# Will this change to a Trainium2 kernel pass its check?

The kernel runs 4 model parts in a row (deberta, fastc, griffin, zamba) on the 8 cores of one Trainium2 chip. It is written with Tile and Bass and kept as a source tree under src/, which a build step joins into one file. The check builds it, runs it in the instruction-level simulator with the race detector on, and compares the outputs with a reference. The source before the change passes.

## The change

~~~diff
--- a/src/common/rms.py
+++ b/src/common/rms.py
@@ -1,15 +1,20 @@
 from src.common.arena import Span
 from src.common.kit import AF, ALU, BF, F32
-def spans(prefix, n, first, last, factors=1):
-    return [Span(f"{prefix}_sq", 2 * n, first, last, copies=2), Span(f"{prefix}_ss", 4 * n, first, last),
+def spans(prefix, n, first, last, factors=1, wide=1):
+    return [Span(f"{prefix}_sq", 2 * n * wide, first, last, copies=2), Span(f"{prefix}_ss", 4 * n, first, last),
             Span(f"{prefix}_rms", 4 * n // 128, first, last), Span(f"{prefix}_rd", 512, first, last, copies=2), Span(f"{prefix}_rb", 4 * n, first, last, copies=factors)]
 def own_squares(k, prefix, bank, tiles):
-    n = tiles[0].shape[1]
-    ps = k.ps(bank, [128, n], F32)
+    n = sum(t.shape[-1] for t in tiles) if len(tiles[0].shape) == 3 else tiles[0].shape[1]
+    ps, at = k.ps(bank, [128, n], F32), 0
     for i, t in enumerate(tiles):
-        sq = k.sb(f"{prefix}_sq", [128, n], BF)
+        sq = k.sb(f"{prefix}_sq", list(t.shape), BF)
         k.nc.scalar.activation(out=sq[:], in_=t, func=AF.Square)
-        k.nc.tensor.matmul(ps[:1], lhsT=k["ones"][:, 0:1], rhs=sq[:], start=i == 0, stop=i == len(tiles) - 1)
+        if len(t.shape) == 3:
+            for j in range(t.shape[1]):
+                k.nc.tensor.matmul(ps[:1, at : at + t.shape[2]], lhsT=k["ones"][:, 0:1], rhs=sq[:, j, :], start=j == 0, stop=j == t.shape[1] - 1)
+            at += t.shape[2]
+        else:
+            k.nc.tensor.matmul(ps[:1], lhsT=k["ones"][:, 0:1], rhs=sq[:], start=i == 0, stop=i == len(tiles) - 1)
     row = k.sb(f"{prefix}_ss", [1, n], F32)
     k.nc.vector.tensor_copy(out=row[:], in_=ps[:1])
     return row
--- a/src/schedule.py
+++ b/src/schedule.py
@@ -103,14 +103,23 @@
     z_output.expect(k, y2, y3)
     k.stream.advance("z.proj", k["z_h"][0:1, 0, 0:16])
     z_inproj.residual(k)
+    z_ssd.split_run(k)
     z_inproj.convolution(k)
-    z_ssd.prepare(k)
+    k.table(AF.Exp)
+    z_ssd.token_columns(k)
+    z_ssd.spreads(k)
+    z_ssd.products(k)
+    z_ssd.scaled_values(k)
+    k.sb("z_fade", [128, 3, 4, 128])
+    z_inproj.gates(k, lambda h: z_ssd.fade(k, h))
+    z_ssd.links(k, 0, 1)
+    mgs = [z_ssd.mix(k, 0)]
+    z_ssd.links(k, 1, 3)
+    mgs.append(z_ssd.mix(k, 1))
     k.window.deliver(g_mlp.rows(k)[:])
-    z_inproj.gate(k)
     export.store(k, 2, y2)
-    z_ssd.run(k)
     z_output.residual_rows(k)
-    z_output.squares(k)
+    z_output.squares(k, [m[:] for m in mgs])
     z_output.project(k, lambda: z_output.norm_factors(k))
     k.window.deliver(z_output.finish(k)[:], 1)
     export.store(k, 3, y3)
--- a/src/zamba/inproj.py
+++ b/src/zamba/inproj.py
@@ -28,12 +28,21 @@
     for i in range(TILES):
         ps = sums[i] if i in sums else product(k, banks, CH + i * 128, 128)
         nc.vector.tensor_tensor(out=u[:, i, PAD : PAD + TOKENS], in0=ps[:], in1=rb[:], op=ALU.mult)
-def gate(k):
-    nc, gz, banks = k.nc, k.sb("z_gz", [128, HEADS, TOKENS]), Banks(k, [2, 3])
-    for i in range(HEADS):
-        t = k.sb("z_t", [128, TOKENS], F32)
-        nc.vector.tensor_tensor(out=t[:], in0=product(k, banks, i * 128, 128)[:], in1=k["z_rb"][:], op=ALU.mult)
-        nc.scalar.activation(out=gz[:, i, :], in_=t[:], func=AF.Silu)
+def gate(k, h):
+    nc, gz, gzo = k.nc, k["z_gz"], k["z_gzo"]
+    t, th = k.sb("z_t", [128, 2, 128], F32), k.sb("z_th", [128, 2, 128], F32)
+    ps = product(k, k["z_gate_banks"], h * 128, 128)
+    nc.vector.scalar_tensor_tensor(out=t[:], in0=ps[:].rearrange("p (a t) -> p a t", a=2), scalar=0.5, in1=k["z_rb"][:].rearrange("p (a t) -> p a t", a=2), op0=ALU.mult, op1=ALU.mult)
+    nc.scalar.activation(out=th[:], in_=t[:], func=AF.Tanh)
+    nc.vector.scalar_tensor_tensor(out=gz[:, :, h, :], in0=th[:], scalar=1.0, in1=t[:], op0=ALU.add, op1=ALU.mult)
+    nc.scalar.activation(out=gzo[:, :, h, :], in_=gz[:, :, h, :], func=AF.Copy, scale=k["z_cols_"].at("g_o", h))
+def gates(k, between):
+    k.t["z_gate_banks"] = Banks(k, [4, 5])
+    k.sb("z_gz", [128, 2, HEADS, 128], F32)
+    k.sb("z_gzo", [128, 2, HEADS, 128], F32)
+    for h in range(HEADS):
+        gate(k, h)
+        between(h)
 def steps(k, ps, rb):
     nc, cols = k.nc, k["z_cols_"]
     dt, da, run = (k.sb("z_dt", [HEADS, TOKENS], F32) for _ in range(3))
--- a/src/zamba/inputs.py
+++ b/src/zamba/inputs.py
@@ -4,6 +4,7 @@
 from src.common.stream import Bundle
 from src.zamba.config import CH, COLS, HEADS, KB, STATE, TAPS, TILES, TOKENS
 from src.zamba.plan import columns
+from src.zamba.ssd import ROWS
 FAR = -1.0e30
 def load(k):
     k.t["z_cols_"] = cols = columns(k)
@@ -17,17 +18,19 @@
     tiny.start()
 def patterns(k):
     nc = k.nc
-    mask = k.sb("z_mask", [128, 384])
+    mask = k.sb("z_mask", [128, 128])
     nc.gpsimd.memset(mask[:], 0.0)
-    for lo, n in ((0, 256), (256, 128)):
-        nc.gpsimd.affine_select(out=mask[:, lo : lo + n], in_=mask[:, lo : lo + n], pattern=[[1, n]], compare_op=ALU.is_ge, fill=FAR, base=0, channel_multiplier=-1)
-    sel = k.sb("z_sel", [HEADS, HEADS, 128], F32)
-    nc.gpsimd.memset(sel[:], 1.0)
-    nc.gpsimd.affine_select(out=sel[:], in_=sel[:], pattern=[[-1, HEADS], [0, 128]], compare_op=ALU.is_equal, fill=0.0, base=0, channel_multiplier=1)
+    nc.gpsimd.affine_select(out=mask[:], in_=mask[:], pattern=[[1, 128]], compare_op=ALU.is_ge, fill=FAR, base=0, channel_multiplier=-1)
+    sel = k.sb("z_sel", [ROWS, HEADS, 128])
+    nc.gpsimd.memset(sel[:], 0.0)
+    for q in range(0, ROWS, 32):
+        nc.gpsimd.tensor_copy(out=sel[q : q + HEADS], in_=k["ident"][:HEADS, :HEADS].unsqueeze(2).broadcast_to([HEADS, HEADS, 128]))
+    nc.gpsimd.memset(k.sb("z_run3", [ROWS, TOKENS])[:], 0.0)
     nc.gpsimd.memset(k.sb("z_one", [HEADS, TOKENS], F32)[:], 1.0)
 def build(k):
     nc, cols = k.nc, k["z_cols_"]
     nc.vector.tensor_copy(out=k.sb("z_skip", [128, HEADS], F32)[:], in_=k["z_skip16"][:])
+    diagonals(k, k.sb("z_dskip", [128, HEADS, 128])[:], 128, lambda h: k["z_skip"][:, h : h + 1])
     gains(k, "z_gains", 2 * KB, lambda i: cols.at("g_a", i))
     diag = k.sb("z_diag", [128, TILES, TAPS, 128])
     for i in range(TILES):
--- a/src/zamba/output.py
+++ b/src/zamba/output.py
@@ -1,28 +1,30 @@
 from src.common import rms, warm
 from src.common.kit import ALU, BF, F32
 from src.zamba.config import D, EPS, HEADS, INNER, TOKENS
+from src.zamba.ssd import SENDS
 TT, OWN, CORES = TOKENS // 128, D // 8, 8
 def expect(k, *roots):
-    k.t["z_everys"] = [k.sb("z_every", [128, CORES, TOKENS]) for _ in range(HEADS)]
-    k.open(*roots, **{f"mo{h}": every[:] for h, every in enumerate(k["z_everys"])}, ss=k.sb("zo_ss8", [8, TOKENS], F32)[:])
+    k.t["z_everys"] = [k.sb(f"z_every{i}", [128, CORES, (hi - lo) * 128]) for i, (_, lo, hi) in enumerate(SENDS)]
+    k.open(*roots, **{f"mo{i}": every[:] for i, every in enumerate(k["z_everys"])}, ss=k.sb("zo_ss8", [8, TOKENS], F32)[:])
 def residual_rows(k):
     ps, x = k.ps(6, [128, TT, OWN], BF), k.sb("z_xrows", [128, TT, OWN])
     for t in range(TT):
         for j in range(2):
             k.nc.tensor.transpose(ps[:, t, j * 128 : (j + 1) * 128], k["z_x"][:, j, t * 128 : (t + 1) * 128], k["ident"][:])
     k.nc.vector.tensor_copy(out=x[:], in_=ps[:])
-def squares(k):
-    k.window.post("ss", rms.own_squares(k, "zo", 6, [m[:] for m in k["z_mgs"]])[:], repeat="R p t -> S (R p) t")
+def squares(k, mgs):
+    k.window.post("ss", rms.own_squares(k, "zo", 6, mgs)[:], repeat="R p t -> S (R p) t")
 def project(k, before_last):
     w = k.stream.get("z_wo")
+    k.t["z_sums"] = sums = [k.ps(t, [128, OWN], F32) for t in range(TT)]
     warm.keep(k, 4, 8)
-    k.t["z_sums"] = sums = [k.ps(t, [128, OWN], F32) for t in range(TT)]
-    for h, every in enumerate(k["z_everys"]):
-        if h == HEADS - 1:
+    for i, (t, lo, hi) in enumerate(SENDS):
+        if i == len(SENDS) - 1:
             before_last()
-        for t, ps in enumerate(sums):
-            for r in range(CORES):
-                k.nc.tensor.matmul(ps[:], lhsT=every[:, r, t * 128 : (t + 1) * 128], rhs=w[:, HEADS * r + h, :], start=h == r == 0, stop=h == HEADS - 1 and r == CORES - 1)
+        for r in range(CORES):
+            for h in range(lo, hi):
+                nth = k["z_everys"][i][:, r, (h - lo) * 128 : (h - lo + 1) * 128]
+                k.nc.tensor.matmul(sums[t][:], lhsT=nth, rhs=w[:, HEADS * r + h, :], start=h == r == 0, stop=r == CORES - 1 and h == HEADS - 1)
 def norm_factors(k):
     k.t["z_rstd"] = rms.factors(k, "zo", 7, k["zo_ss8"], INNER, EPS)
 def finish(k):
--- a/src/zamba/plan.py
+++ b/src/zamba/plan.py
@@ -9,16 +9,16 @@
     s = Span
     out = [
         s("z_h", KB * ROW, "g.in", "z.ssd"), s("z_ss8", 2 * ROW, "g.in", "z.proj"), s("z_x", 2 * ROW, "z.proj", "z.out"), s("z_wf", KB * COLS * 2, "g.in", "z.ssd"), s("z_gains", 2 * KB * 256, "f.qkv", "z.ssd"),
-        s("z_diag", TAPS * TILES * 256, "f.qkv", "z.conv"), s("z_mask", 384 * 2, "d.end", "z.ssd"), s("z_sel", HEADS * 512, "d.end", "z.ssd"), s("z_one", 4 * TOKENS, "d.end", "z.ssd"),
-        s("z_negA", 4, "f.qkv", "z.ssd"), s("z_skip", 4 * HEADS, "f.qkv", "z.ssd"), s("z_dtw", 2 * KB * HEADS * 2, "d.mlp", "z.in"), s("z_skip16", 2 * HEADS, "d.in", "f.qkv"),
-        s("z_gz", HEADS * ROW, "z.conv", "z.ssd"), s("z_t", 2 * ROW, "z.conv", copies=3), s("z_u", TILES * (TOKENS + PAD + 1) * 2, "z.proj", "z.conv"),
+        s("z_diag", TAPS * TILES * 256, "f.qkv", "z.conv"), s("z_mask", 256, "d.end", "z.ssd"), s("z_sel", HEADS * 256, "d.end", "z.ssd"), s("z_run3", ROW, "d.end", "z.ssd"), s("z_dskip", HEADS * 256, "f.qkv", "z.ssd"), s("z_one", 4 * TOKENS, "d.end", "z.ssd"),
+        s("z_negA", 4, "f.qkv", "z.ssd"), s("z_skip", 4 * HEADS, "f.qkv"), s("z_dtw", 2 * KB * HEADS * 2, "d.mlp", "z.in"), s("z_skip16", 2 * HEADS, "d.in", "f.qkv"),
+        s("z_gz", 2 * HEADS * ROW, "z.conv", "z.ssd"), s("z_gzo", 2 * HEADS * ROW, "z.conv", "z.ssd"), s("z_t", 2 * ROW, "z.conv", copies=3), s("z_th", 2 * ROW, "z.conv", copies=3), s("z_rest", 2 * ROW, "z.conv"), s("z_mid", ROW, "z.conv"), s("z_u", TILES * (TOKENS + PAD + 1) * 2, "z.proj", "z.conv"),
         s("z_uc", TILES * ROW, "z.conv", "z.ssd"), s("z_dt", 2 * ROW, "z.proj", "z.ssd", copies=3), s("z_run", 64, "z.conv", "z.ssd"),
-        s("z_G", 384 * 2, "z.ssd"), s("z_fade", 384 * 2, "z.ssd", copies=4), s("z_link", 384 * 2, "z.ssd", copies=2),
-        s("z_vd", 2 * HEADS * 256, "z.ssd"), s("z_mg", 2 * ROW, "z.ssd", copies=8), s("z_mo", ROW, "z.ssd", "z.out", copies=HEADS),
-        s("z_every", 8 * ROW, "z.proj", "z.out", copies=HEADS), s("z_xrows", 2 * ROW, "z.ssd", "z.end"), s("y3", 2 * ROW, "z.end"), s("y3_all", 2 * D * 2, "g.end", "z.end"), s("zo_ss8", 2 * ROW, "z.proj", "z.end"),
+        s("z_G", 384 * 2, "z.conv", "z.ssd"), s("z_fade", HEADS * 384 * 2, "z.conv", "z.ssd"), s("z_link", HEADS * 384 * 2, "z.conv", "z.ssd"),
+        s("z_vd", 2 * HEADS * 256, "z.conv", "z.ssd"), s("z_mg", HEADS * 512, "z.ssd", copies=2), s("z_mo", HEADS * 256, "z.ssd", "z.out", copies=2),
+        s("z_every0", 16 * ROW, "z.proj", "z.out"), s("z_every1", 8 * ROW, "z.proj", "z.out"), s("z_every2", 8 * ROW, "z.proj", "z.out"), s("z_xrows", 2 * ROW, "z.ssd", "z.end"), s("y3", 2 * ROW, "z.end"), s("y3_all", 2 * D * 2, "g.end", "z.end"), s("zo_ss8", 2 * ROW, "z.proj", "z.end"),
     ]
     out += Columns.spans("z_cols", 16 + TAPS * TILES + HEADS + 2, "d.in", "d.out", "z.end")
-    return out + rms.spans("z", TOKENS, "g.end", "z.ssd") + rms.spans("zo", TOKENS, "z.ssd", "z.end")
+    return out + rms.spans("z", TOKENS, "g.end", "z.ssd") + rms.spans("zo", TOKENS, "z.ssd", "z.end", wide=2)
 def columns(k):
     def v(name):
         return k.ins["zamba_" + name]
--- a/src/zamba/ssd.py
+++ b/src/zamba/ssd.py
@@ -1,8 +1,9 @@
-from src.common import warm
 from src.common.arena import Banks
 from src.common.kit import AF, ALU, BF, F32
 from src.zamba.config import HEADS, HD, TOKENS
 BLOCKS = ((0, 0, 256), (1, 256, 128))
+ROWS = 96
+SENDS = ((0, 0, HEADS), (1, 0, HEADS // 2), (1, HEADS // 2, HEADS))
 def token_columns(k):
     dt, run = k["z_dts"]
     ps, cols = k.ps(3, [128, 2, 2 * HEADS], F32), k.sb("z_run", [128, 2, 2 * HEADS], F32)
@@ -11,55 +12,59 @@
             k.nc.tensor.transpose(ps[:, b, i * HEADS : (i + 1) * HEADS], t[:, b * 128 : (b + 1) * 128], k["ident32"][:HEADS, :HEADS])
     k.nc.vector.tensor_scalar(out=cols[:, :, :HEADS], in0=ps[:, :, :HEADS], scalar1=-1.0, scalar2=None, op0=ALU.mult)
     k.nc.vector.tensor_copy(out=cols[:, :, HEADS:], in_=ps[:, :, HEADS:])
-    return cols
-def scaled_values(k, cols):
-    banks, vd = Banks(k, [4, 5]), k.sb("z_vd", [128, 2, HEADS, HD])
+    k.t["z_cols3"] = cols
+def split_run(k):
+    pool, run, rows = k.nc.gpsimd, k["z_dts"][1], k["z_run3"]
+    rest, mid = k.sb("z_rest", [HEADS, TOKENS], F32), k.sb("z_mid", [HEADS, TOKENS])
+    pool.tensor_copy(out=rows[:HEADS], in_=run[:])
+    pool.tensor_tensor(out=rest[:], in0=run[:], in1=rows[:HEADS], op=ALU.subtract)
+    pool.tensor_copy(out=mid[:], in_=rest[:])
+    pool.tensor_copy(out=rows[32 : 32 + HEADS], in_=mid[:])
+    pool.tensor_tensor(out=rows[64 : 64 + HEADS], in0=rest[:], in1=mid[:], op=ALU.subtract)
+def spreads(k):
+    nc, k.t["z_spreads"] = k.nc, []
+    for h, bank in enumerate((0, 1, 6, 7)):
+        ps = k.ps(bank, [128, 384], F32)
+        for b, lo, n in BLOCKS:
+            nc.tensor.matmul(ps[:, lo : lo + n], lhsT=k["z_sel"][:, h, :], rhs=k["z_run3"][:, TOKENS - n :], start=b == 0, stop=False, skip_group_check=True)
+        for b, lo, n in BLOCKS:
+            nc.tensor.matmul(ps[:, lo : lo + 128], lhsT=k["ident"][:], rhs=k["z_mask"][:], start=False, stop=b == 1, skip_group_check=True)
+        k["z_spreads"].append(ps)
+def scaled_values(k):
+    banks, vd, cols = Banks(k, [4, 5]), k.sb("z_vd", [128, 2, HEADS, HD]), k["z_cols3"]
     for b in range(2):
         ps = banks.take([128, HEADS, HD], BF)
         for h in range(HEADS):
             k.nc.tensor.transpose(ps[:, h, :], k["z_uc"][:, h, b * 128 : (b + 1) * 128], k["ident"][:])
         for h in range(HEADS):
             k.nc.vector.tensor_scalar(out=vd[:, b, h, :], in0=ps[:, h, :], scalar1=cols[:, b, HEADS + h : HEADS + h + 1], scalar2=None, op0=ALU.mult)
-    return vd
-def prepare(k):
-    nc, run = k.nc, k["z_dts"][1]
-    k.t["z_cols3"], k.t["z_spreads"] = token_columns(k), []
-    for h, bank in enumerate((0, 1, 6, 7)):
-        ps = k.ps(bank, [128, 384], F32)
-        for b, lo, n in BLOCKS:
-            nc.tensor.matmul(ps[:, lo : lo + n], lhsT=k["z_sel"][:, h, :], rhs=run[:, TOKENS - n :], start=b == 0, stop=False, skip_group_check=True)
-        nc.tensor.matmul(ps[:], lhsT=k["ident"][:], rhs=k["z_mask"][:], start=False, stop=True, skip_group_check=True)
-        k["z_spreads"].append(ps)
-def fades(k, cols):
-    out = []
-    for h, ps in enumerate(k["z_spreads"]):
-        fade = k.sb("z_fade", [128, 384])
-        for b, lo, n in BLOCKS:
-            k.nc.scalar.activation(out=fade[:, lo : lo + n], in_=ps[:, lo : lo + n], func=AF.Exp, bias=cols[:, b, h : h + 1], scale=1.0)
-        out.append(fade)
-    return out
-def run(k):
-    nc, uc, cols = k.nc, k["z_uc"], k["z_cols3"]
-    put, get = uc[:, HEADS, :], uc[:, HEADS + 1, :]
+def products(k):
+    put, get = k["z_uc"][:, HEADS, :], k["z_uc"][:, HEADS + 1, :]
     ps, G = k.ps(2, [128, 384], F32), k.sb("z_G", [128, 384])
     for b, lo, n in BLOCKS:
-        nc.tensor.matmul(ps[:, lo : lo + n], lhsT=put[:, b * 128 : (b + 1) * 128], rhs=get[:, TOKENS - n :], start=True, stop=True)
-    nc.vector.tensor_copy(out=G[:], in_=ps[:])
-    vd = scaled_values(k, cols)
-    fade = fades(k, cols)
-    mixes = Banks(k, [2, 3])
-    k.t["z_mgs"] = []
+        k.nc.tensor.matmul(ps[:, lo : lo + n], lhsT=put[:, b * 128 : (b + 1) * 128], rhs=get[:, TOKENS - n :], start=True, stop=True)
+    k.nc.vector.tensor_copy(out=G[:], in_=ps[:])
+def fade(k, h):
+    out, ps, cols = k["z_fade"], k["z_spreads"][h], k["z_cols3"]
+    k.nc.scalar.activation(out=out[:, 0:2, h, :], in_=ps[:, :256].rearrange("p (b t) -> p b t", b=2), func=AF.Exp, bias=cols[:, 0, h : h + 1], scale=1.0)
+    k.nc.scalar.activation(out=out[:, 2, h, :], in_=ps[:, 256:], func=AF.Exp, bias=cols[:, 1, h : h + 1], scale=1.0)
+def links(k, first, last):
+    link = k.t.get("z_link") or k.sb("z_link", [128, 3, HEADS, 128])
+    n = last - first
+    G = k["z_G"][:, first * 128 : last * 128].rearrange("p (b t) -> p b t", b=n).unsqueeze(2).broadcast_to([128, n, HEADS, 128])
+    k.nc.vector.tensor_tensor(out=link[:, first:last], in0=k["z_fade"][:, first:last], in1=G, op=ALU.mult)
+def mix(k, t):
+    nc, vd, link = k.nc, k["z_vd"], k["z_link"]
+    ps = k.ps((2, 3)[t], [128, HEADS, 128], F32)
     for h in range(HEADS):
-        link = k.sb("z_link", [128, 384])
-        nc.vector.tensor_tensor(out=link[:], in0=fade[h][:], in1=G[:], op=ALU.mult)
-        warm.keep(k, 4, 4)
-        ps = mixes.take([128, TOKENS], F32)
-        for b, lo, n in BLOCKS:
-            nc.tensor.matmul(ps[:, TOKENS - n :], lhsT=vd[:, b, h, :], rhs=link[:, lo : lo + n], start=b == 0, stop=b == 1)
-        t, mg, mo = k.sb("z_mg", [128, TOKENS], F32), k.sb("z_mg", [128, TOKENS], F32), k.sb("z_mo", [128, TOKENS])
-        nc.vector.scalar_tensor_tensor(out=t[:], in0=uc[:, h, :], scalar=k["z_skip"][:, h : h + 1], in1=ps[:], op0=ALU.mult, op1=ALU.add)
-        nc.vector.tensor_tensor(out=mg[:], in0=t[:], in1=k["z_gz"][:, h, :], op=ALU.mult)
-        nc.scalar.activation(out=mo[:], in_=mg[:], func=AF.Copy, scale=k["z_cols_"].at("g_o", h))
-        k.window.post(f"mo{h}", mo[:], repeat="R p t -> S p R t")
-        k["z_mgs"].append(mg)
+        pairs = [(vd[:, b, h, :], link[:, b + t, h, :]) for b in range(t + 1)] + [(k["z_dskip"][:, h, :], k["z_uc"][:, h, t * 128 : (t + 1) * 128])]
+        for i, (lhsT, rhs) in enumerate(pairs):
+            nc.tensor.matmul(ps[:, h, :], lhsT=lhsT, rhs=rhs, start=i == 0, stop=i == len(pairs) - 1)
+    mo, mg = k.sb("z_mo", [128, HEADS, 128]), k.sb("z_mg", [128, HEADS, 128], F32)
+    for i, (tile, lo, hi) in enumerate(SENDS):
+        if tile == t:
+            nc.vector.tensor_tensor(out=mo[:, lo:hi], in0=ps[:, lo:hi], in1=k["z_gzo"][:, t, lo:hi, :], op=ALU.mult)
+            k.window.post(f"mo{i}", mo[:, lo:hi].rearrange("p h t -> p (h t)"), repeat="R p t -> S p R t")
+    nc.vector.tensor_tensor(out=mg[:], in0=ps[:], in1=k["z_gz"][:, t], op=ALU.mult)
+    return mg
 
~~~

## Review

Which files make up src/, so that the memory planner, the window posts and the stream code that the change leans on can be located?

~~~text
$ wc -l src/*
     1 src/NAME
   206 src/build.py
    65 src/common/arena.py
    44 src/common/columns.py
    21 src/common/consts.py
    22 src/common/counts.py
    36 src/common/exchange.py
    17 src/common/export.py
    26 src/common/fold.py
    35 src/common/kit.py
    21 src/common/matmul.py
    42 src/common/mlp.py
    45 src/common/norms.py
    21 src/common/pipeline.py
    32 src/common/rms.py
    64 src/common/softmax.py
    52 src/common/stream.py
     8 src/common/taps.py
    34 src/common/vectors.py
    12 src/common/warm.py
    35 src/deberta/attention.py
    14 src/deberta/config.py
    51 src/deberta/inputs.py
    21 src/deberta/mlp.py
    27 src/deberta/output.py
    39 src/deberta/plan.py
    33 src/deberta/qkv.py
    29 src/fastc/attention.py
     8 src/fastc/config.py
    42 src/fastc/conv.py
    21 src/fastc/ffn.py
    52 src/fastc/inputs.py
     8 src/fastc/output.py
    57 src/fastc/plan.py
    53 src/fastc/qkv.py
    10 src/fastc/tail.py
    16 src/griffin/channels.py
    13 src/griffin/config.py
    50 src/griffin/inproj.py
    25 src/griffin/inputs.py
    56 src/griffin/mlp.py
    14 src/griffin/output.py
    58 src/griffin/plan.py
    49 src/griffin/recurrent.py
     9 src/main.py
   132 src/schedule.py
    13 src/zamba/config.py
    51 src/zamba/inproj.py
    45 src/zamba/inputs.py
    32 src/zamba/output.py
    40 src/zamba/plan.py
    64 src/zamba/ssd.py
  1971 total
~~~

The listing names src/common/arena.py with 65 lines. How does arena.py place spans, give out copies and hand out PSUM banks?

~~~text
$ cat -n src/common/arena.py | sed -n '1,65p'
1	import random
2	from concourse import bass
3	SBUF_BYTES = 192 * 1024
4	BANK_BYTES = 2048
5	BANKS = 8
6	ALIGN = 32
7	TRIES = 400
8	class Span:
9	    def __init__(self, name, nbytes, first, last=None, copies=1):
10	        self.name, self.first, self.last, self.copies = name, first, last or first, copies
11	        self.nbytes = -(-nbytes // ALIGN) * ALIGN
12	def lay_out(spans, stages):
13	    at = {s: i for i, s in enumerate(stages)}
14	    named = {}
15	    for s in spans:
16	        one = named.setdefault(s.name, (s.nbytes, s.copies, []))
17	        assert one[:2] == (s.nbytes, s.copies) and at[s.first] <= at[s.last], s.name
18	        one[2].append((at[s.first], at[s.last]))
19	    def size(item):
20	        return item[1][0] * item[1][1]
21	    def life(item):
22	        return sum(b - a + 1 for a, b in item[1][2])
23	    seed = random.Random(1)
24	    for _ in range(TRIES):
25	        by_size, by_life, noise = seed.uniform(0.5, 2.5), seed.uniform(0, 3), seed.uniform(0, 1)
26	        order = sorted(named.items(), key=lambda x: -(size(x) ** by_size) * life(x) ** by_life * seed.uniform(1 - noise / 2, 1 + noise))
27	        plan, peak = place(order)
28	        if peak <= SBUF_BYTES:
29	            return plan
30	    use = [sum(size(item) for item in named.items() if any(a <= i <= b for a, b in item[1][2])) // 1024 for i in range(len(stages))]
31	    raise AssertionError(f"no plan fits: KB used by stage are {dict(zip(stages, use))}")
32	def place(items):
33	    placed, plan = [], {}
34	    for name, (nbytes, copies, lives) in items:
35	        size = nbytes * copies
36	        busy = sorted((o, o + n) for o, n, other in placed if any(x <= b and a <= y for a, b in lives for x, y in other))
37	        off = 0
38	        for lo, hi in busy:
39	            if off + size <= lo:
40	                break
41	            off = max(off, hi)
42	        placed.append((off, size, lives))
43	        plan[name] = (off, nbytes, copies)
44	    return plan, max(o + n for o, n, _ in placed)
45	class Arena:
46	    def __init__(self, tc, stack, spans, stages):
47	        self.plan = lay_out(spans, stages)
48	        self.turn = {}
49	        self.sbuf = stack.enter_context(tc.tile_pool(name="arena", bufs=1))
50	        self.psum = stack.enter_context(tc.tile_pool(name="banks", bufs=1, space=bass.MemoryType.PSUM))
51	    def sb(self, name, shape, dtype):
52	        off, nbytes, copies = self.plan[name]
53	        i = self.turn.get(name, 0)
54	        self.turn[name] = i + 1
55	        return self.sbuf.tile(shape, dtype, name=f"{name}_{i}", tag=f"{name}_{i}", offset=off + nbytes * (i % copies))
56	    def ps(self, bank, shape, dtype):
57	        i = self.turn["bank"] = self.turn.get("bank", 0) + 1
58	        return self.psum.tile(shape, dtype, name=f"ps{i}", tag=f"ps{i}", offset=bank * BANK_BYTES)
59	class Banks:
60	    def __init__(self, kit, banks, width=1):
61	        self.kit, self.banks, self.width, self.i = kit, banks, width, 0
62	    def take(self, shape, dtype):
63	        bank = self.banks[self.i % len(self.banks)]
64	        self.i += 1
65	        return self.kit.ps(bank, shape, dtype)
~~~

The arena gives every span name one fixed byte range for all its stage intervals, tiles rotate through copies, and a bank is its fixed 2048 bytes. The change posts the heads before the delivery of g_mlp.rows. How do post, deliver and close in the window of exchange.py count and wait?

~~~text
$ cat -n src/common/exchange.py | sed -n '1,36p'
1	from concourse import mybir
2	from concourse.libnrt import PhysicalAddress, get_dma_mask_from_physical, logical_to_physical_core_id
3	CORES = 8
4	GROUPS = [list(range(CORES))]
5	ROOT_ENGINES = 4
6	def route_to_root(arm):
7	    rank = arm.logical % CORES
8	    root = logical_to_physical_core_id(arm.logical - rank, arm.node_id_4, trn_type="TRN2")
9	    free = get_dma_mask_from_physical(arm.pa.phys, root)
10	    usable = [e for e in range(16) if free >> e & 1]
11	    first = rank * ROOT_ENGINES
12	    mask = sum(1 << usable[(first + i) % len(usable)] for i in range(ROOT_ENGINES))
13	    return rank, PhysicalAddress.from_phys(root), mask
14	class Part:
15	    def __init__(self, buf, place, src=None):
16	        self.buf, self.place, self.src = buf, place, src
17	class Window:
18	    def __init__(self, kit, dsts, roots=()):
19	        self.kit, self.dsts, self.roots = kit, dsts, roots
20	        outs = [*dsts.values()] + [root.buf for root in roots]
21	        self.block = kit.tc.collective(replica_groups=GROUPS, shared_outs=outs, sems=len(outs))
22	        self.cc = self.block.__enter__()
23	        self.sems = dict(zip([*dsts, *range(len(roots))], self.cc.sems))
24	    def post(self, name, src, **pattern):
25	        cc, dst, sem = self.cc, self.dsts[name], self.sems[name]
26	        inc = cc.remote_dma_broadcast_einops(dst, src, remote_sem=sem, **pattern)
27	        cc.wait_inc(sem, inc, acquire=[dst])
28	    def deliver(self, src, i=0):
29	        cc, root, sem = self.cc, self.roots[i], self.sems[i]
30	        for arm in self.kit.tc.SwitchCoreId([mybir.EngineType.Pool]):
31	            rank, pa, mask = route_to_root(arm)
32	            cc.remote_dma(root.place(rank), src, remote_sem=sem, pid=pa.pnc, routing_id=pa.rid, dma_engine_mask=mask)
33	            if rank == 0:
34	                cc.wait_inc(sem, CORES * ROOT_ENGINES, acquire=[root.buf])
35	    def close(self):
36	        self.block.__exit__(None, None, None)
~~~

Each dst has its own semaphore, so mo0, mo1, mo2 and ss do not share counts. Which source files define the remote broadcast and wait_inc?

~~~text
$ grep -rnE 'def (remote_dma|remote_dma_broadcast_einops|wait_inc|collective|_release|acquire)|remote_dma_broadcast_einops' lib/concourse
(library or docs, not printed)
~~~

Lines 727 and 952 of tile.py define wait_inc and remote_dma_broadcast_einops. The rows delivery now follows both mixes. Which spans of the griffin plan end in z.conv or z.ssd, and which does g_mlp.rows touch?

~~~text
$ grep -rnE 'z\.(conv|ssd|proj|out|end|in)"|STAGES =|def rows' src
src/griffin/config.py:10:STAGES = ["g.in", "g.proj", "g.gate", "g.scan", "g.out", "g.mlp", "g.down", "g.end"]
src/griffin/mlp.py:51:def rows(k):
src/griffin/plan.py:18:        s("g_x1", 2 * ROW, "g.out", "z.out"), s("g_x1g", HROW, "g.out", "g.mlp", copies=2), s("g_hall", KD * HROW, "g.in", "g.end", copies=2),
src/griffin/plan.py:19:        s("g_ss8", 2 * HROW, "g.in", "g.end", copies=2), s("g_every0", 16 * HROW, "g.in", "z.proj", copies=2), s("g_every1", 8 * HROW, "g.in", "z.proj", copies=2),
src/griffin/plan.py:21:        s("g_hid0", 2 * HROW, "g.mlp", "z.in", copies=2), s("g_hid1", HROW, "g.mlp", "z.proj", copies=2), s("g_y", 2 * HROW, "g.end", "z.proj", copies=2), s("y2T", ROW, "g.end", "z.out"), s("g_rows", ROW, "z.conv", "z.out"),
src/griffin/plan.py:25:    return out + rms.spans("g", HALF, "g.out", "z.proj", 2)
src/griffin/plan.py:57:        whole("g_down", [128, FF // 128, 128], tiles("w_mdown"), "f.qkv", "z.proj"),
src/deberta/config.py:9:STAGES = ["d.in", "d.qkv", "d.attn", "d.out", "d.mlp", "d.end"]
src/schedule.py:37:STAGES = D_STAGES + F_STAGES + G_STAGES + Z_STAGES
src/schedule.py:104:    k.stream.advance("z.proj", k["z_h"][0:1, 0, 0:16])
src/common/export.py:3:def rows(k, index, n, f):
src/common/columns.py:37:def rows_of(ap, width=128):
src/fastc/config.py:6:STAGES = ["f.ffn1", "f.qkv", "f.attn", "f.out", "f.conv", "f.ffn2", "f.end"]
src/zamba/config.py:10:STAGES = ["z.in", "z.proj", "z.conv", "z.ssd", "z.out", "z.end"]
src/zamba/plan.py:11:        s("z_h", KB * ROW, "g.in", "z.ssd"), s("z_ss8", 2 * ROW, "g.in", "z.proj"), s("z_x", 2 * ROW, "z.proj", "z.out"), s("z_wf", KB * COLS * 2, "g.in", "z.ssd"), s("z_gains", 2 * KB * 256, "f.qkv", "z.ssd"),
src/zamba/plan.py:12:        s("z_diag", TAPS * TILES * 256, "f.qkv", "z.conv"), s("z_mask", 384 * 2, "d.end", "z.ssd"), s("z_sel", HEADS * 512, "d.end", "z.ssd"), s("z_one", 4 * TOKENS, "d.end", "z.ssd"),
src/zamba/plan.py:13:        s("z_negA", 4, "f.qkv", "z.ssd"), s("z_skip", 4 * HEADS, "f.qkv", "z.ssd"), s("z_dtw", 2 * KB * HEADS * 2, "d.mlp", "z.in"), s("z_skip16", 2 * HEADS, "d.in", "f.qkv"),
src/zamba/plan.py:14:        s("z_gz", HEADS * ROW, "z.conv", "z.ssd"), s("z_t", 2 * ROW, "z.conv", copies=3), s("z_u", TILES * (TOKENS + PAD + 1) * 2, "z.proj", "z.conv"),
src/zamba/plan.py:15:        s("z_uc", TILES * ROW, "z.conv", "z.ssd"), s("z_dt", 2 * ROW, "z.proj", "z.ssd", copies=3), s("z_run", 64, "z.conv", "z.ssd"),
src/zamba/plan.py:16:        s("z_G", 384 * 2, "z.ssd"), s("z_fade", 384 * 2, "z.ssd", copies=4), s("z_link", 384 * 2, "z.ssd", copies=2),
src/zamba/plan.py:17:        s("z_vd", 2 * HEADS * 256, "z.ssd"), s("z_mg", 2 * ROW, "z.ssd", copies=8), s("z_mo", ROW, "z.ssd", "z.out", copies=HEADS),
src/zamba/plan.py:18:        s("z_every", 8 * ROW, "z.proj", "z.out", copies=HEADS), s("z_xrows", 2 * ROW, "z.ssd", "z.end"), s("y3", 2 * ROW, "z.end"), s("y3_all", 2 * D * 2, "g.end", "z.end"), s("zo_ss8", 2 * ROW, "z.proj", "z.end"),
src/zamba/plan.py:20:    out += Columns.spans("z_cols", 16 + TAPS * TILES + HEADS + 2, "d.in", "d.out", "z.end")
src/zamba/plan.py:21:    return out + rms.spans("z", TOKENS, "g.end", "z.ssd") + rms.spans("zo", TOKENS, "z.ssd", "z.end")
src/zamba/plan.py:36:        Load("z_v", [128, 2 * KB, CH], [((every,) * 3, u[:, :, ds(k.rank("sync") * CH, CH)])], "f.out", "z.in"),
src/zamba/plan.py:37:        Load("z_z", [128, 2 * KB, CH], [((every,) * 3, z)], "f.out", "z.ssd"),
src/zamba/plan.py:38:        Load("z_pg", [128, 2 * KB, 2 * STATE], pg, "f.out", "z.in"),
src/zamba/plan.py:40:    return out + [Load("z_wo", [128, INNER // 128, D // 8], [((every,) * 3, tiles("w_o"))], "z.proj", "z.out")]
~~~

What does griffin/mlp.py do in rows and finish, with which banks and tiles?

~~~text
$ cat -n src/griffin/mlp.py | sed -n '1,56p'
1	from src.common import rms
2	from src.common.arena import Banks
3	from src.common.kit import AF, ALU, BF, F32
4	from src.common.matmul import accumulate
5	from src.griffin.config import D, EPS, HALF, HID, KD, MH, TOKENS
6	PARTS = ((0, 1), (2,))
7	F_BANK, S_BANK = 6, 7
8	class Hidden:
9	    def __init__(self, k, half, banks):
10	        self.k, self.half, self.banks, self.ps, self.gl = k, half, banks, {}, {}
11	        self.parts = [k.sb(f"g_hid{p}", [128, len(units), HALF]) for p, units in enumerate(PARTS)]
12	    def product(self, m, up):
13	        k, at = self.k, m * 128 + up * HID
14	        ps = self.ps[m, up] = self.banks.take([128, HALF], F32)
15	        accumulate(k.nc, ps[:], [(k.stream.get("g_gu")[:, f, at : at + 128], k[f"g_hall{self.half}"][:, f, :]) for f in range(KD)])
16	    def gate(self, m):
17	        k, t = self.k, self.k.sb("g_t", [128, HALF], F32)
18	        gl = self.gl[m] = k.sb("g_gl", [128, HALF], F32)
19	        k.nc.vector.tensor_tensor(out=t[:], in0=self.ps[m, 0][:], in1=self.rb[:], op=ALU.mult)
20	        k.nc.scalar.activation(out=gl[:], in_=t[:], func=AF.Gelu_apprx_tanh)
21	    def unit(self, m):
22	        p = next(p for p, units in enumerate(PARTS) if m in units)
23	        self.k.nc.vector.tensor_tensor(out=self.parts[p][:, m - PARTS[p][0], :], in0=self.ps[m, 1][:], in1=self.gl[m][:], op=ALU.mult)
24	        if m == PARTS[p][-1]:
25	            self.k.window.post(f"hid{self.half}{p}", self.parts[p][:].rearrange("p m t -> p (m t)"), repeat="R p t -> S p R t")
26	    def first(self):
27	        k = self.k
28	        self.product(0, 0)
29	        r = rms.factors(k, "g", F_BANK, k[f"g_ss{self.half}"], D, EPS)
30	        self.product(0, 1)
31	        self.product(1, 0)
32	        self.rb = k.t[f"g_rb{self.half}"] = rms.spread(k, "g", S_BANK, r)
33	        self.product(1, 1)
34	        self.gate(0)
35	        self.gate(1)
36	        self.unit(0)
37	        self.unit(1)
38	    def last(self):
39	        self.product(2, 0)
40	        self.product(2, 1)
41	        self.gate(2)
42	        self.unit(2)
43	def finish(k, half):
44	    w, here = k.stream.get("g_down"), slice(half * HALF, (half + 1) * HALF)
45	    y2T = k["y2T"] if half else k.sb("y2T", [128, TOKENS])
46	    ps, y, every = k.ps(4 + half, [128, HALF], F32), k.sb("g_y", [128, HALF], F32), k[f"g_everys{half}"]
47	    pairs = [(w[:, MH * r + m, :], every[p][:, r, i * HALF : (i + 1) * HALF]) for p, units in enumerate(PARTS) for i, m in enumerate(units) for r in range(8)]
48	    accumulate(k.nc, ps[:], pairs)
49	    k.nc.vector.tensor_tensor(out=y[:], in0=ps[:], in1=k[f"g_rb{half}"][:], op=ALU.mult)
50	    k.nc.vector.tensor_tensor(out=y2T[:, here], in0=y[:], in1=k["g_x1"][:, here], op=ALU.add)
51	def rows(k):
52	    ps, out = k.ps(2, [128, 4, 128], BF), k.sb("g_rows", [128, 4, 128])
53	    for a in range(4):
54	        k.nc.tensor.transpose(ps[:, a, :], k["y2T"][:, a * 128 : (a + 1) * 128], k["ident"][:])
55	    k.nc.vector.tensor_copy(out=out[:], in_=ps[:])
56	    return out
~~~

g_mlp.rows uses bank 2 and reads y2T, whose span like that of g_rows ends at z.out, so the later delivery reads live bytes. The wait of a post is at line 727 of tile.py, as the earlier grep showed. Does it block Pool at the point of wait_inc?

~~~text
$ cat -n lib/concourse/tile.py | sed -n '725,804p'
(library or docs, not printed)
~~~

tile.py lines 745 to 754 showed that on a slot of the block (not a kept semaphore) and without block_collective the wait marker itself executes nothing, so Pool does not block at the marker. In mix(1) the tile z_mo is posted in part and then written further; the lines read did not show when a send's source counts as read. Which lines of tile.py document a send's source being overwritten?

~~~text
$ grep -rnE '(overwrit|writes? of|rewrit|reus)[a-z ]*(the |its |a |their )*(source|in_ap)|source[s]? (is|are|may|must|can) |sends? (has|have) read|exact_deps' lib/concourse/tile.py
(library or docs, not printed)
~~~

In tile.py line 666 belongs to the rules for sends with local_sem. What do lines 604 to 683 say of a source in use?

~~~text
$ cat -n lib/concourse/tile.py | sed -n '604,683p'
(library or docs, not printed)
~~~

tile.py lines 632 to 636 showed that a send without local_sem gets one of Tile's few completion semaphores. In spreads, columns 0 to 255 now get no stop=True. Do the chip and library pages state whether data are readable before stop and what start=False does beside a started region of one bank?

~~~text
$ grep -rnE 'skip_group_check|stop=(True|False)|pending.zero|no stop|without (a )?stop' docs
(library or docs, not printed)
~~~

Line 113 says stop has no effect on hardware but closes a simulator group; line 169 states that the simulator's group check allows one open group for each bank and quadrant, and line 226 how two groups can share one. What do lines 154 to 176 of 02-psum.md say of reads of an open group and of skipped checks?

~~~text
$ cat -n docs/trainium-docs/memories/02-psum.md | sed -n '154,176p'
(library or docs, not printed)
~~~

Lines 166 to 171 show that a skipped matmul opens no group and that start=True clears only bits, so the missing stop and the successive groups in mix are allowed. A remaining hazard is room and sizes in the arena. What values do HEADS, KB, CH, TOKENS and STATE have in the zamba config, against the new spans?

~~~text
$ cat -n src/zamba/config.py | sed -n '1,13p'
1	TOKENS, D, BLOCK, INNER, STATE = 256, 2048, 1024, 4096, 128
2	HEADS, HD = 4, 128
3	CH = HEADS * HD
4	KB = BLOCK // 128
5	TILES = HEADS + 2
6	COLS = 2 * CH + 2 * STATE + HEADS
7	FT = D // 128
8	TAPS, PAD = 4, 3
9	EPS = 1e-5
10	STAGES = ["z.in", "z.proj", "z.conv", "z.ssd", "z.out", "z.end"]
11	ALL = ("core_a", "core_b", "hbm")
12	SPEC = {f"zamba_{m}": (None, ALL) for m in ("w_z", "w_dt", "w_o")}
13	SPEC |= {f"zamba_{v}": (ALL,) for v in ("dt_bias", "a_log", "skip", "g_o")}
~~~

The config gives HEADS 4, KB 8, TOKENS 256. Whether lay_out finds a plan for the new spans stays open. Does the changed kernel build and match the reference?

## Verdict

1. The change splits run into bf16 parts on Pool, computes the gate's Silu by Tanh, batches heads per 128-token tile, and sends three mo buffers before the y2 rows.
2. Sends: exchange.py lines 21 to 27 give every destination its own semaphore. tile.py lines 745 to 754 say that the marker of wait_inc on a slot (not a kept semaphore) without block_collective itself executes nothing, so Pool does not stop at it. The rows read y2T, whose span ends at z.out.
3. Source z_mo: post mo1 reads heads 0 and 1, then DVE writes heads 2 and 3, which are other bytes; by tile.py lines 632 to 636 a send without local_sem gets one of Tile's few completion semaphores.
4. 02-psum.md lines 166 to 169 say that start=True clears bits of the bank and skipped matmuls open no group. In mix each head's group closes before the next starts; the spreads start once per bank. Columns 0 to 255 without stop are harmless.
5. Values: link blocks 0, 1 and 2 match BLOCKS, 0.5x(1+tanh(0.5x)) equals Silu, and the SENDS order agrees with the z_wo index.
6. Open: whether lay_out in arena.py finds a plan with the larger z.conv spans, and the truth value of a tile in links. Both likely hold; the heaviest risk is the plan.

Forecast: passes.

## The check

~~~text
tile_stack_deberta_fastc_griffin_zamba.py: 49 modules, 1827 lines
Relative error of output 0 in the simulator: 3.490e-03
Relative error of output 1 in the simulator: 4.742e-03
Relative error of output 2 in the simulator: 7.218e-03
Relative error of output 3 in the simulator: 8.224e-03
1 passed
~~~

## What the pass rests on

The check passed with output 3 at a relative error of 8.224e-03, so the plan fits; the use in links does not by itself test the truth value of the tile, since a second z_link would hold the blocks that mix(1) reads. The spread tiles in banks 0, 1, 6 and 7 live until the fades between the gates. Does a gate bank shared with a live spread stop the kernel?

The banks 4 and 5 of the gates keep them clear of the spread tiles, which spreads places in banks 0, 1, 6 and 7. The fade of head h is emitted after the gate of head h. With banks 6 and 7, the product of head 0 would need the slot of the spread of head 2, whose reader, the fade of head 2, stands behind the Tanh of head 0 on the scalar queue. The product then waits for a release that itself waits for the product, so Tile's scheduler should find a cycle at the build.

~~~diff
--- a/src/zamba/inproj.py
+++ b/src/zamba/inproj.py
@@ -37,7 +37,7 @@
     nc.vector.scalar_tensor_tensor(out=gz[:, :, h, :], in0=th[:], scalar=1.0, in1=t[:], op0=ALU.add, op1=ALU.mult)
     nc.scalar.activation(out=gzo[:, :, h, :], in_=gz[:, :, h, :], func=AF.Copy, scale=k["z_cols_"].at("g_o", h))
 def gates(k, between):
-    k.t["z_gate_banks"] = Banks(k, [4, 5])
+    k.t["z_gate_banks"] = Banks(k, [6, 7])
     k.sb("z_gz", [128, 2, HEADS, 128], F32)
     k.sb("z_gzo", [128, 2, HEADS, 128], F32)
     for h in range(HEADS):
~~~

Likely a deadlock at the build: Tile's scheduler should report instructions waiting for a tile slot in bank 6, held by the spread of head 2, and the 8 cores should never run.

~~~text
tile_stack_deberta_fastc_griffin_zamba.py: 49 modules, 1827 lines
E   concourse.bass_interp.DeadlockException: Deadlock detected!
E   Tile ps229_4247 (needed by I-4248, InstMatmult from src/common/matmul.py:7) is waiting for a slot of tag 'ps229' (without tag= or offset=, a tile's tag is its name) of pool 'banks' (bufs=1); live tiles on the bytes of that tag's free slots: ps224_4208.
E   If tiles on the same bytes must be live at the same time, give one of them other bytes, for example with offset= or a larger ring window.
Core 0 deadlocked waiting for tile slot ps229_4247 (space=PSUM, bytes=262144, tag=Some("ps229_banks_100")) in I-4248
(cores stuck: [0]; every core's waits and its program are in check.log)
1 failed
~~~

## Why

In the passing version src/zamba/ssd.py puts the four spread tiles in PSUM banks 0, 1, 6 and 7, and gates in src/zamba/inproj.py takes banks 4 and 5. Each fade is emitted after its head's gate, so no spread has been read when the first gate product needs a bank. With banks 6 and 7 that product needs the bytes of head 2's spread, whose fade stands behind head 0's Tanh on the scalar queue, and that Tanh needs the product. The build stopped there: ps229 waited on live ps224, by allocation order these two tiles. The runs do not isolate the moved sends, the split of run or the Tanh form. To carry away: gate products in banks apart from the unread spreads held, and with fades between the gates, banks 6 and 7 failed.

Read before the verdict: src/common/arena.py:1-65, src/common/exchange.py:1-36, src/griffin/mlp.py:1-56, lib/concourse/tile.py:725-804, lib/concourse/tile.py:604-683, docs/trainium-docs/memories/02-psum.md:154-176, src/zamba/config.py:1-13.
